# Will this change to a Trainium2 kernel pass its check?

The kernel runs 3 model parts in a row (vith, minicpm2, bitnet) on the 8 cores of one Trainium2 chip. It is written with Tile and Bass and kept as a source tree under src/, which a build step joins into one file. The check builds it, runs it in the instruction-level simulator with the race detector on, and compares the outputs with a reference. The source before the change passes.

## The change

~~~diff
--- a/src/bitnet/ffn.py
+++ b/src/bitnet/ffn.py
@@ -1,6 +1,7 @@
 from src.common.env import ACT, ALU, BF16, F32, P
 from src.common.mm import accumulate, over
-from src.common.weave import Pause
+from src.common.pipeline import Pipeline
+from src.common.weave import Pause, pe
 from src.bitnet.config import HM, KH, MY_D, MY_HID, TOKENS
 def hidden(env, rings, port, every, rs, weights):
     nc, tile = env.nc, env.arena.tile
@@ -28,9 +29,11 @@
     env.copy(mine[:], pt[:], "dve")
     port.gather(mine[:].rearrange("p k t -> p (k t)"))
 def down(env, ring, hidall, wd, x1):
-    ps = env.arena.bank(ring, [TOKENS, MY_D])
-    yield from accumulate(env, ps[:], over(8 * KH, lambda k: hidall[:, k // KH, (k % KH) * TOKENS : (k % KH + 1) * TOKENS], lambda k: wd[:, k, :]), MY_D)
     y = env.arena.tile("b_y2", [TOKENS, MY_D])
-    env.nc.vector.tensor_tensor(y[:], ps[:], x1[:], ALU.add)
+    with Pipeline(env, "b_down", [hidall, wd], [x1, y]) as line:
+        ps = line.bank(ring, [TOKENS, MY_D])
+        line.fill(ps, [(hidall[:, k // KH, (k % KH) * TOKENS : (k % KH + 1) * TOKENS], wd[:, k, :]) for k in range(8 * KH)])
+        line.empty(env.nc.vector, env.nc.vector.tensor_tensor, y[:], ps[:], x1[:], ALU.add)
+    yield pe(MY_D, 8 * KH)
     return y
 
--- a/src/bitnet/oproj.py
+++ b/src/bitnet/oproj.py
@@ -1,16 +1,19 @@
 from src.common.env import ALU, AXIS, BF16, F32, P
 from src.common.exchange import Move
-from src.common.mm import accumulate, over
 from src.common.norms import inv_sqrt, square_sum
+from src.common.pipeline import Pipeline
+from src.common.weave import pe
 from src.bitnet.config import D, MY_D, QH, TOKENS
 SEND = 3 * 96 + 2
 def project(env, rings, port, mixall, wo, x, gain):
     nc, tile = env.nc, env.arena.tile
     mix = mixall[:].rearrange("p r (b h) -> p (r b) h", h=QH)
-    ps = env.arena.bank(rings["mm"], [TOKENS, MY_D])
-    yield from accumulate(env, ps[:], over(QH, lambda h: mix[:, :, h], lambda h: wo[:, h, :]), MY_D)
     x1, xb = tile("b_x1", [TOKENS, MY_D], F32), tile("b_xb", [TOKENS, 384])
-    nc.vector.tensor_tensor(x1[:], ps[:], x[:], ALU.add)
+    with Pipeline(env, "b_o", [mixall, wo], [x, x1]) as line:
+        ps = line.bank(rings["mm"], [TOKENS, MY_D])
+        line.fill(ps, [(mix[:, :, h], wo[:, h, :]) for h in range(QH)])
+        line.empty(nc.vector, nc.vector.tensor_tensor, x1[:], ps[:], x[:], ALU.add)
+    yield pe(MY_D, QH)
     nc.vector.tensor_copy(xb[:, 0:MY_D], x1[:])
     nc.vector.tensor_copy(xb[:, MY_D:384], x1[:, 256:320])
     ss = env.arena.small()
--- a/src/bitnet/qkv.py
+++ b/src/bitnet/qkv.py
@@ -1,20 +1,23 @@
 from src.common.env import P
 from src.common.exchange import Landing, Move
-from src.common.mm import accumulate, over
+from src.common.pipeline import Pipeline
+from src.common.weave import pe
 from src.bitnet.config import KD, MY_B
 def landings():
     return [Landing(f"b_{name}g", [MY_B, 8, n]) for name, n in (("q", 320), ("k", 80), ("v", 80))]
 def project(env, ring, port, hT, w):
-    nc, tile = env.nc, env.arena.tile
-    ps = env.arena.bank(ring, [96, 480])
+    nc = env.nc
+    part = env.arena.tile("b_qkvp", [96, 480])
     rows = hT[:].rearrange("p r (o k) -> p (r o) k", k=KD)
-    yield from accumulate(env, ps[:], over(KD, lambda k: rows[:, 0:96, k], lambda k: w[:, k, :]), 480)
-    part = tile("b_qkvp", [96, 480])
-    nc.vector.tensor_copy(part[:, 0:320], ps[:, 0:320])
-    nc.scalar.copy(part[:, 320:480], ps[:, 320:480])
+    with Pipeline(env, "b_qkv", [hT, w], [part]) as line:
+        ps = line.bank(ring, [96, 480])
+        line.fill(ps, [(rows[:, 0:96, k], w[:, k, :]) for k in range(KD)])
+        line.empty(nc.vector, nc.vector.tensor_copy, part[:, 0:320], ps[:, 0:320])
+        line.empty(nc.scalar, nc.scalar.copy, part[:, 320:480], ps[:, 320:480])
     moves, c0 = [], 0
     for got, n in zip(port.tiles, (320, 80, 80)):
         moves.append(Move(got[:], part[:, c0 : c0 + n], rearrange="R (S i) f -> S i R f"))
         c0 += n
     port.send(moves)
+    yield pe(480, KD)
 
--- a/src/common/pipeline.py
+++ b/src/common/pipeline.py
@@ -2,7 +2,7 @@
     def __init__(self, env, name, reads, others):
         self.env, self.name, self.reads, self.others = env, name, reads, others
         self.filled, self.emptied = env.semaphores
-        self.banks, self.done = [], {}
+        self.banks, self.done, self.steps = [], {}, 0
     def __enter__(self):
         self.section = self.env.tc.tile_critical(name=self.name, done=self.done)
         self.section.__enter__()
@@ -14,12 +14,12 @@
         for k, (lhsT, rhs) in enumerate(pairs):
             last = self.env.nc.tensor.matmul(ps[:], lhsT=lhsT, rhs=rhs, start=k == 0, stop=k == len(pairs) - 1)
         last.then_inc(self.filled, 1)
-    def empty(self, op, out, ps, *rest, **named):
-        self.env.nc.scalar.wait_ge(self.filled, len(self.banks))
-        op(out, ps, *rest, **named).then_inc(self.emptied, 1)
+    def empty(self, engine, op, *operands, **named):
+        engine.wait_ge(self.filled, len(self.banks))
+        op(*operands, **named).then_inc(self.emptied, 1)
+        self.steps += 1
     def __exit__(self, *error):
-        n = len(self.banks)
-        self.done[(self.filled, n)] = [t[:] for t in self.reads]
-        self.done[(self.emptied, n)] = [t[:] for t in (*self.banks, *self.others)]
+        self.done[(self.filled, len(self.banks))] = [t[:] for t in self.reads]
+        self.done[(self.emptied, self.steps)] = [t[:] for t in (*self.banks, *self.others)]
         return self.section.__exit__(*error)
 
--- a/src/vith/qkv.py
+++ b/src/vith/qkv.py
@@ -12,11 +12,11 @@
             for w, b, dst, scale in ((wk, cols["bk"], kT, 1.0), (wq, cols["bq_s"], qT, SCALE)):
                 ps = line.bank("xy.mm", [DH, group.width])
                 line.fill(ps, [(w[:, k, h * DH : (h + 1) * DH], hT[:, k, :]) for k in range(KD)])
-                line.empty(nc.scalar.activation, dst[:, h, group.tokens], ps[:], ACT.Identity, bias=b[0:DH, h : h + 1], scale=scale)
+                line.empty(nc.scalar, nc.scalar.activation, dst[:, h, group.tokens], ps[:], ACT.Identity, bias=b[0:DH, h : h + 1], scale=scale)
 def project_v(env, group, hT, wv, out):
     with Pipeline(env, f"v{group.name}", [hT, wv], [out[2]]) as line:
         for j, m in enumerate(group.chunks):
             ps = line.bank("xy.mm", [P, MY_HEADS * DH])
             line.fill(ps, [(hT[:, k, j * P : (j + 1) * P], wv[:, k, :]) for k in range(KD)])
-            line.empty(env.nc.scalar.activation, out[2][:, m, :], ps[:], ACT.Copy)
+            line.empty(env.nc.scalar, env.nc.scalar.activation, out[2][:, m, :], ps[:], ACT.Copy)
 
~~~

## Review

The change moves three bitnet projections into Pipeline sections and lets one section carry drains on two engines. This look is to show how src/common/pipeline.py takes banks, waits and declares its done semaphores before the change.

~~~text
$ cat -n src/common/pipeline.py | sed -n '1,40p'
1	class Pipeline:
2	    def __init__(self, env, name, reads, others):
3	        self.env, self.name, self.reads, self.others = env, name, reads, others
4	        self.filled, self.emptied = env.semaphores
5	        self.banks, self.done = [], {}
6	    def __enter__(self):
7	        self.section = self.env.tc.tile_critical(name=self.name, done=self.done)
8	        self.section.__enter__()
9	        return self
10	    def bank(self, ring, shape):
11	        self.banks.append(self.env.arena.bank(ring, shape))
12	        return self.banks[-1]
13	    def fill(self, ps, pairs):
14	        for k, (lhsT, rhs) in enumerate(pairs):
15	            last = self.env.nc.tensor.matmul(ps[:], lhsT=lhsT, rhs=rhs, start=k == 0, stop=k == len(pairs) - 1)
16	        last.then_inc(self.filled, 1)
17	    def empty(self, op, out, ps, *rest, **named):
18	        self.env.nc.scalar.wait_ge(self.filled, len(self.banks))
19	        op(out, ps, *rest, **named).then_inc(self.emptied, 1)
20	    def __exit__(self, *error):
21	        n = len(self.banks)
22	        self.done[(self.filled, n)] = [t[:] for t in self.reads]
23	        self.done[(self.emptied, n)] = [t[:] for t in (*self.banks, *self.others)]
24	        return self.section.__exit__(*error)
~~~

This look asks which pages of docs/ explain tile_critical with done.

~~~text
$ grep -rnE 'done=|tile_critical' docs
(library or docs, not printed)
~~~

The grep pointed to docs/trainium-docs/programming-models/02-tile.md lines 118 to 160 for the rules of sections with done, and said that values count from the entry. This look asks what those rules demand of values, increments and waits.

~~~text
$ cat -n docs/trainium-docs/programming-models/02-tile.md | sed -n '114,172p'
(library or docs, not printed)
~~~

The page showed that values count from the entry, that an increment of a listed semaphore waits for the previous section's count on it, and that the body must order its own instructions. This look asks how src/common/arena.py places tiles and banks.

~~~text
$ cat -n src/common/arena.py | sed -n '1,80p'
1	from random import Random
2	from concourse import mybir
3	from src.common.env import BF16, F32
4	from src.common.rehearsal import Ghost
5	CAPACITY = 212800
6	ALIGN = 32
7	BANK = 2048
8	def size_of(note):
9	    n = mybir.dt.size(note["dtype"])
10	    for d in note["shape"][1:]:
11	        n *= d
12	    return -(-n // ALIGN) * ALIGN
13	def items_of(notes):
14	    items = {}
15	    for n in notes:
16	        key, size = (n["name"], n["slot"]), size_of(n)
17	        old = items.get(key, (0, n["first"], n["last"]))
18	        items[key] = (max(size, old[0]), min(n["first"], old[1]), max(n["last"], old[2]))
19	    return [(k, *v) for k, v in items.items()]
20	def place(notes, tries=400):
21	    items = items_of(notes)
22	    span = max(i[3] for i in items)[0]
23	    best = None
24	    for n in range(tries):
25	        rng = Random(n)
26	        life, noise = (n % 8) / 4, 0.0 if n < 8 else 0.6
27	        weight = lambda i: i[1] * (1 + life * (i[3][0] - i[2][0]) / span) * (1 + noise * rng.random())
28	        offsets, failed = place_in_order(sorted(items, key=lambda i: (-weight(i), i[0])))
29	        if not failed:
30	            return offsets
31	        best = failed if best is None or failed[1] < best[1] else best
32	    key, size, first, last = best
33	    raise AssertionError(f"arena: no room for {key} ({size} bytes, {first}..{last}): {crowd(items, first, last)}")
34	def place_in_order(items):
35	    done, offsets = [], {}
36	    for key, size, first, last in items:
37	        at = 0
38	        for start, end, f, l in sorted(done):
39	            if f <= last and first <= l and start < at + size and at < end:
40	                at = end
41	        if at + size > CAPACITY:
42	            return None, (key, size, first, last)
43	        done.append((at, at + size, first, last))
44	        offsets[key] = at
45	    return offsets, None
46	def crowd(items, first, last):
47	    moments = sorted({i[2] for i in items if first <= i[2] <= last} | {first})
48	    total, when = max((sum(i[1] for i in items if i[2] <= t <= i[3]), t) for t in moments)
49	    alive = sorted(((i[1], i[0][0]) for i in items if i[2] <= when <= i[3]), reverse=True)
50	    return f"{total} bytes at {when}: {alive[:24]}"
51	class Arena:
52	    def __init__(self, rings, rehearsal, sbuf=None, psum=None, sends=()):
53	        self.rings, self.sbuf, self.psum = rings, sbuf, psum
54	        self.rehearsal = None if sbuf else rehearsal
55	        self.offsets = place(rehearsal.tiles) if sbuf else None
56	        self.sends, self.landings = sends, rehearsal.landings
57	        self.turns = {}
58	    def tile(self, name, shape, dtype=BF16, slots=1):
59	        if self.rehearsal:
60	            return self.rehearsal.tile(name, shape, dtype, slots)
61	        turn = self.turns[name] = self.turns.get(name, -1) + 1
62	        return self.sbuf.tile(shape, dtype, name=name, tag=f"{name}_{turn}", offset=self.offsets[name, turn % slots])
63	    def small(self, width=1, dtype=F32):
64	        return self.tile("small", [128, width], dtype, slots=48)
65	    def bank(self, ring, shape, dtype=F32):
66	        if self.rehearsal:
67	            return Ghost(None, list(shape))
68	        turn = self.turns[ring] = self.turns.get(ring, -1) + 1
69	        bank = self.rings[ring][turn % len(self.rings[ring])]
70	        return self.psum.tile(shape, dtype, name=f"ps_{ring}", tag=f"ps_{ring}_{turn}", offset=bank * BANK)
~~~

This look asks what docs/ say of the race detector.

~~~text
$ grep -rnE '[Rr]ace detector|semaphore race|increments? (of|from|by) (two|several|different)|unordered increment|can meet' docs
(library or docs, not printed)
~~~

The grep pointed to docs/trainium-docs/memories/02-psum.md lines 189 and 206, where engines that share a PSUM bank without order are reported. This look asks whether two readers on DVE and ACT, as in the changed qkv, count as such a conflict.

~~~text
$ cat -n docs/trainium-docs/memories/02-psum.md | sed -n '178,212p'
(library or docs, not printed)
~~~

The page counts unordered ACT and DVE reads of one bank and quadrant as a conflict even on disjoint columns, and says the detector enforces it. This look asks where lib/ implements PsumBankConflict.

~~~text
$ grep -rnE 'PsumBankConflict|psum_bank_conflict|bank_conflict|bank collision' lib/concourse
(library or docs, not printed)
~~~

This look asks, for the case that a body is checked by tile dependencies, what docs/ say of Tile ordering two engines on one PSUM bank in ordinary code and in sections.

~~~text
$ grep -rnE 'PsumBankConflict|same (PSUM )?bank|per bank|PSUM bank' docs/trainium-docs/programming-models
(library or docs, not printed)
~~~

The lib grep pointed to lib/concourse/race_detector.pyi line 44. This look asks what the detector stub says of a bank conflict between two reads.

~~~text
$ cat -n lib/concourse/race_detector.pyi | sed -n '20,75p'
(library or docs, not printed)
~~~

This look asks for the drain in src/bitnet/qkv.py before the change, with its two engines and columns, to compare with the section.

~~~text
$ cat -n src/bitnet/qkv.py | sed -n '1,22p'
1	from src.common.env import P
2	from src.common.exchange import Landing, Move
3	from src.common.mm import accumulate, over
4	from src.bitnet.config import KD, MY_B
5	def landings():
6	    return [Landing(f"b_{name}g", [MY_B, 8, n]) for name, n in (("q", 320), ("k", 80), ("v", 80))]
7	def project(env, ring, port, hT, w):
8	    nc, tile = env.nc, env.arena.tile
9	    ps = env.arena.bank(ring, [96, 480])
10	    rows = hT[:].rearrange("p r (o k) -> p (r o) k", k=KD)
11	    yield from accumulate(env, ps[:], over(KD, lambda k: rows[:, 0:96, k], lambda k: w[:, k, :]), 480)
12	    part = tile("b_qkvp", [96, 480])
13	    nc.vector.tensor_copy(part[:, 0:320], ps[:, 0:320])
14	    nc.scalar.copy(part[:, 320:480], ps[:, 320:480])
15	    moves, c0 = [], 0
16	    for got, n in zip(port.tiles, (320, 80, 80)):
17	        moves.append(Move(got[:], part[:, c0 : c0 + n], rearrange="R (S i) f -> S i R f"))
18	        c0 += n
19	    port.send(moves)
~~~

The P10 row at 02-tile.md line 303 speaks of serialized same-bank pairs within a tensor, cut short in print. This look asks for the rest of the row and any exception for a section body.

~~~text
$ cat -n docs/trainium-docs/programming-models/02-tile.md | sed -n '300,305p'
(library or docs, not printed)
~~~

Line 303 of 02-tile.md showed that Tile serializes same-bank pairs within a tensor, and its exception concerns matmuls, PE transposes and row tiles; line 118 says that Tile puts no waits between the instructions of a section's body. The verdict rests on the qkv drain by two engines. Does the check report the PSUM bank conflict between those two reads?

## Verdict

1. The change puts three bitnet projections into Pipeline sections and lets empty name an engine.
2. In src/bitnet/qkv.py lines 13 and 14, DVE copies ps columns 0:320 and ACT copies 320:480, partitions 0 to 95 of one PSUM tile. 1920 bytes (480 times 4) fit one bank of 2048 (arena.py line 7). As ordinary code, Tile serialized that same-bank pair (02-tile.md line 303).
3. In section b_qkv both engines wait for filled >= 1, and each copy then increments emptied. Neither engine waits for the other: 02-tile.md line 118 says that Tile puts no waits between the instructions of a section's body. The emptied rule at line 157 orders increments against previous sections, not within this one.
4. The detector class (race_detector.pyi lines 44 to 49) reports two engines that access one bank and quadrant unordered, reads included, bytes irrelevant. This should fire.
5. Counts: b_qkv makes 1 + 1 = 2 increments of emptied and lists 2; b_o and b_down list 1. The section consumes entry-relative values, so reuse is closed by lines 147 and 157.
6. b_o and b_down drain on DVE alone, and list inputs, outputs and banks; emptied covers ps.
7. Placement is rehearsed; whether shifted lifetimes still fit 212800 bytes was not worked out and stays open, weighed as less likely.

Forecast: data race.

## The check

~~~text
tile_stack_vith_minicpm2_bitnet.py: 47 modules, 1615 lines
E   concourse.bass_interp.WorkerRaceCondition: Worker process crashed during simulation: 1 (exit code 1), 2 (exit code 1), 4 (exit code 1), 5 (exit code 1), 6 (exit code 1), 7 (exit code 1), 8 (exit code 1)
E   Worker 1 raised bass_rust.PsumBankConflict: PSUM bank conflict (core 0): DVE READ(ps_x.mm_2075) and the earlier Activation READ(ps_x.mm_2075) both use PSUM bank 1, partitions 0-31, and nothing orders them: the earlier instruction is Activation instruction #154 and engine DVE is only synchronized with Activation instructions through #153. Two engines may not access one 2048-byte PSUM bank within the same 32-partition quadrant at the same time, reads included and whether or not their bytes overlap (here partitions 0-95 on Activation and 0-95 on DVE): the bank is one single-ported RAM per partition and the hardware does not arbitrate. On trn2 the NEFF runs to completion and NRT reports TRAINIUM_NC_ERROR_TYPE_PSUM_COLLISION (NRT_EXEC_COMPLETED_WITH_ERR, code 1004), a colliding read can return corrupted data and a colliding Activation or DVE write is mostly dropped; measured for every pairing of a PE write, an Activation read or write and a DVE read or write in one block, clean across quadrants and across banks. Order the two with a semaphore wait, or put them on different banks. (neu
E   Prior Instruction I-2099 : ACT TensorCopy wait:S[filled]>=13 out=[dt.bfloat16@b_qkvp_2072_set+320:[[480, 96], [1, 160]]] in=[dt.float32@ps_x.mm_2075_set+320:[[480, 96], [1, 160]]]  update:S[emptied]++1 layer=timed_kernel
E   Current Instruction I-2097 : DVE TensorCopy wait:S[filled]>=13 out=[dt.bfloat16@b_qkvp_2072_set:[[480, 96], [1, 320]]] in=[dt.float32@ps_x.mm_2075_set:[[480, 96], [1, 320]]]  update:S[emptied]++1 layer=timed_kernel
E   Prior READ AP: PhysicalAccessPattern(ap=[[480, 96], [1, 160]], offset=320, dtype=dt.float32, dynamic_ap_info=None, memref='ps_x.mm_2075', memsetref='ps_x.mm_2075_set', shape_register=None, bass_ap=None)
E   Current READ AP: PhysicalAccessPattern(ap=[[480, 96], [1, 320]], offset=0, dtype=dt.float32, dynamic_ap_info=None, memref='ps_x.mm_2075', memsetref='ps_x.mm_2075_set', shape_register=None, bass_ap=None)
E   Prior Instruction Traceback:
E     File "test_sim_stack_vith_minicpm2_bitnet.py", line 1161, in test_tile_stack_vith_minicpm2_bitnet
E       _rtest()
E     File "test_sim_stack_vith_minicpm2_bitnet.py", line 867, in test_tile_stack_vith_minicpm2_bitnet
E       _ret = tile_stack_vith_minicpm2_bitnet_kernel(tc, ins, outs)
E     File "src/main.py:8, in tile_stack_vith_minicpm2_bitnet_kernel
E       schedule__emit(tc, ins, outs)
E     File "src/schedule.py:44, in schedule__emit
E       schedule__program(common_env__Env(tc, tc.nc, ins, outs, common_arena__Arena(schedule__BANKS, rehearsal, sbuf, psum, sends), pid))
E     File "src/schedule.py:71, in schedule__program
E       common_weave__weave(env, [("a", schedule__express(env, s)), ("b", schedule__back(env, s)), ("out", schedule__outputs(env, s)), ("cache", schedule__cache(env, s))])
E     File "src/common/weave.py:47, in common_weave__weave
E       p = next(left[name][0])
E     File "src/schedule.py:77, in schedule__express
E       yield from bitnet_chain__chain(env, s, schedule__X)
E     File "src/bitnet/chain.py:12, in bitnet_chain__chain
E       yield from bitnet_qkv__project(env, rings["mm"], new, ah.tile, t["b_wqkv"])
E     File "src/bitnet/qkv.py:16, in bitnet_qkv__project
E       line.empty(nc.scalar, nc.scalar.copy, part[:, 320:480], ps[:, 320:480])
E     File "src/common/pipeline.py:19, in empty
E       op(*operands, **named).then_inc(self.emptied, 1)
E   Current Instruction Traceback:
E     File "test_sim_stack_vith_minicpm2_bitnet.py", line 1161, in test_tile_stack_vith_minicpm2_bitnet
E       _rtest()
E     File "test_sim_stack_vith_minicpm2_bitnet.py", line 867, in test_tile_stack_vith_minicpm2_bitnet
E       _ret = tile_stack_vith_minicpm2_bitnet_kernel(tc, ins, outs)
E     File "src/main.py:8, in tile_stack_vith_minicpm2_bitnet_kernel
E       schedule__emit(tc, ins, outs)
E     File "src/schedule.py:44, in schedule__emit
E       schedule__program(common_env__Env(tc, tc.nc, ins, outs, common_arena__Arena(schedule__BANKS, rehearsal, sbuf, psum, sends), pid))
E     File "src/schedule.py:71, in schedule__program
E       common_weave__weave(env, [("a", schedule__express(env, s)), ("b", schedule__back(env, s)), ("out", schedule__outputs(env, s)), ("cache", schedule__cache(env, s))])
E     File "src/common/weave.py:47, in common_weave__weave
E       p = next(left[name][0])
...
E       line.empty(nc.vector, nc.vector.tensor_copy, part[:, 0:320], ps[:, 0:320])
E     File "src/common/pipeline.py:19, in empty
E       op(*operands, **named).then_inc(self.emptied, 1)
E   (The other workers' errors are in this exception's `raised`, and on stderr.)
1 failed
~~~

## Finding the cause

The check did report the bank conflict: DVE read ps_x.mm_2075 on bank 1, partitions 0-31, unordered with ACT instruction I-2099. Both wait for filled >= 13 alone. This patch drains the bank with one DVE copy. Does the kernel then pass?

The message names PsumBankConflict on core 0: DVE I-2097 reads columns 0:320 and ACT I-2099 reads columns 320:480 of ps_x.mm_2075, both on bank 1, partitions 0 to 95. Both copies wait for filled >= 13 and then increment emptied, so the matmuls are ordered before them, but neither copy is ordered with the other. Before the change they were ordinary code, where Tile serializes same-bank accesses to one tensor, apart from pairs of matmuls or of PE transposes. The change moved them into the section b_qkv of src/bitnet/qkv.py, where Tile adds no waits between body instructions. The conflict was raised at the DVE copy, with the ACT copy of line 16 as the earlier access. One DVE copy of all 480 columns removes the second reader; the section then counts one emptied step.

~~~diff
--- a/src/bitnet/qkv.py
+++ b/src/bitnet/qkv.py
@@ -12,8 +12,7 @@
     with Pipeline(env, "b_qkv", [hT, w], [part]) as line:
         ps = line.bank(ring, [96, 480])
         line.fill(ps, [(rows[:, 0:96, k], w[:, k, :]) for k in range(KD)])
-        line.empty(nc.vector, nc.vector.tensor_copy, part[:, 0:320], ps[:, 0:320])
-        line.empty(nc.scalar, nc.scalar.copy, part[:, 320:480], ps[:, 320:480])
+        line.empty(nc.vector, nc.vector.tensor_copy, part[:], ps[:])
     moves, c0 = [], 0
     for got, n in zip(port.tiles, (320, 80, 80)):
         moves.append(Move(got[:], part[:, c0 : c0 + n], rearrange="R (S i) f -> S i R f"))
~~~

The kernel likely passes: b_qkv, b_o and b_down each drain one bank on DVE after the filled wait, and steps lists one emptied increment for each. The remaining risk is a later failure that the first race hid, such as a placement or another order, which is likely small.

~~~text
tile_stack_vith_minicpm2_bitnet.py: 47 modules, 1614 lines
Relative error of output 0 in the simulator: 3.750e-03
Relative error of output 1 in the simulator: 4.215e-03
Relative error of output 2 in the simulator: 7.184e-03
1 passed
~~~

## Why

In src/bitnet/qkv.py the change put two drains of the PSUM tile ps into the section b_qkv: DVE copies columns 0:320 and ACT copies columns 320:480. Each copy waits for filled and then increments emptied, so both follow the matmuls, but neither waits for the other. According to 02-tile.md, Tile puts no waits between the instructions of a tile_critical body. The run of the changed kernel stopped with PsumBankConflict on bank 1, naming these two reads. With one DVE copy of the whole tile, the next run passed; a wait between the two copies was not tried.

In these runs, unordered DVE and ACT reads of one bank and quadrant inside a section failed, while the same split as ordinary Tile code before the change, and a single-engine drain inside the section, passed.

Read before the verdict: src/common/pipeline.py:1-40, docs/trainium-docs/programming-models/02-tile.md:114-172, src/common/arena.py:1-80, docs/trainium-docs/memories/02-psum.md:178-212, lib/concourse/race_detector.pyi:20-75, src/bitnet/qkv.py:1-22, docs/trainium-docs/programming-models/02-tile.md:300-305.
